# Will this change to a Trainium2 kernel pass its check?

The kernel runs 3 model parts in a row (fnetl, yuan, dsdec) on the 8 cores of one Trainium2 chip. It is written with Tile and Bass and kept as a source tree under src/, which a build step joins into one file. The check builds it, runs it in the instruction-level simulator with the race detector on, and compares the outputs with a reference. The source before the change passes.

## The change

~~~diff
--- a/src/common/pe.py
+++ b/src/common/pe.py
@@ -7,4 +7,9 @@
         nc.tensor.matmul(out, lhsT=lhsT, rhs=rhs, start=opens, stop=True, skip_group_check=True)
 def flip(nc, out, block, ident):
     nc.tensor.transpose(out, block, ident)
+def keep_warm(nc, a, n):
+    bank = a.bank((128, 4, 128))
+    ones = a["ones"][:].unsqueeze(1).to_broadcast([128, 4, 128])
+    for _ in range(n):
+        nc.tensor.matmul(bank[:], lhsT=a["ident"][:], rhs=ones, start=True, stop=True)
 
--- a/src/common/places.py
+++ b/src/common/places.py
@@ -1,32 +1,33 @@
 PLACES = {
-    "ones": 0, "d_new": 256, "d_mix": 256, "d_pall": 256, "f_sin_t": 1280, "y_cos": 1280, "y_pta": 1280,
-    "y_sqa": 1280, "y_h2a": 1280, "d_qn": 1280, "d_krrow": 1280, "d_p": 1280, "y_stb": 1408, "y_sin": 1920,
-    "d_h": 2432, "y_mask": 2560, "vec_rows": 2816, "d_qr": 3200, "d_krraw": 3200, "d_rope_vec": 3328, "d_pnew": 3392,
-    "f_cos_d.3": 3584, "y_twice": 3584, "f_cen": 3584, "y_xallb": 3584, "y_partb0": 6400, "f_w_down.0": 7680,
-    "y_n": 7680, "d_hid": 11136, "d_yT": 11136, "y_rot": 11776, "y_xa": 11776, "y_wg.0": 12032, "y_partb1": 12032,
-    "y_recvb0": 16768, "d_y": 16768, "y_wg.1": 17536, "y_recvb1": 21504, "y_wg.2": 23040, "d_h4": 26240,
-    "y_tail": 26240, "y_wg.3": 28544, "d_x4": 30336, "y_rows": 31872, "d_part": 33408, "y_wu.0": 34048,
-    "ident": 39552, "y_wo.0": 39808, "d_wo.0": 39808, "d_wo.1": 41856, "d_qrp": 43904, "d_pdiag": 43904,
-    "y_wu.2": 44096, "f_g_b": 49600, "y_mixa": 49600, "d_wo.3": 49600, "y_mixb": 49856, "y_sta": 50880,
-    "y_wu.3": 51648, "f_w_down.1": 57152, "y_wd.0": 57152, "f_w_up.0": 61248, "y_wd.1": 63296, "f_w_up.1": 65344,
-    "f_all0": 69440, "y_wd.2": 69440, "f_xT0": 74560, "y_cos_rows": 75200, "y_cos_rest": 75456, "power": 75584,
-    "f_all1": 75648, "y_wd.3": 75648, "f_xT1": 80768, "y_sin_rows": 81408, "y_sin_rest": 81664, "f_recv0": 81792,
-    "y_h": 81792, "d_lat.0": 81792, "d_wd.0": 81792, "f_recv1": 87040, "d_wd.1": 87936, "d_lat.1": 89984,
-    "y_hall": 92288, "d_opart": 94080, "f_cos_d.0": 97408, "f_part0": 97408, "y_xb": 98176, "parts_in": 99200,
-    "d_turn": 101504, "d_rope_rows": 101760, "vec_raw": 102016, "f_b_b": 102528, "d_which": 105344, "y_wq.0": 105408,
-    "y_ptb": 105408, "d_latT.0": 105408, "d_wu.2": 105408, "y_wk.0": 109504, "d_pT": 110912, "d_wd.2": 110912,
-    "f_cos_d.1": 113600, "f_hid": 113600, "y_mallb": 113600, "d_lat.2": 113600, "d_wd.3": 117056, "f_cos_d.2": 117696,
-    "y_wo.1": 121792, "d_latT.1": 121792, "d_wu.0": 123200, "y_wk.1": 125888, "d_wuk": 125888, "y_sqb": 125888,
-    "d_ctx": 128704, "onesf": 129984, "y_wv.0": 130496, "d_wq.0": 130496, "d_wg.0": 130496, "y_wq.1": 134592,
-    "d_wg.1": 136000, "d_wq.1": 136640, "y_wv.1": 138688, "d_krT": 141504, "d_newT": 141568, "vec": 142784,
-    "f_sin_d.0": 142976, "y_stalla": 142976, "f_y": 143232, "y_hid": 143232, "f_part1": 145280, "y_v": 145280,
-    "f_sin_d.1": 147072, "d_wuv": 147072, "y_malla": 149120, "d_latT.2": 149120, "d_wu.3": 149120,
-    "f_sin_d.2": 151168, "y_res": 151168, "y_q": 152448, "y_k": 153728, "f_res": 155264, "y_hsend": 156672,
-    "y_wu.1": 157312, "f_sin_d.3": 162816, "y_rsend": 162816, "d_wo.2": 162816, "y_xalla": 164864, "d_rope": 166912,
-    "d_wg.2": 166912, "y_resin": 167168, "d_wkv": 167168, "f_x.0": 168448, "d_rotn": 169600, "f_x.1": 170496,
-    "d_wg.3": 172416, "f_x.2": 172544, "d_wukT": 172672, "f_x.3": 174592, "d_gc": 174720, "y_pa": 175744,
-    "f_cos_t": 176640, "f_x.4": 177920, "d_ctxall": 177920, "y_stallb": 178304, "d_x": 179328, "vec_blocks": 180096,
-    "f_own": 180288, "d_sq": 180288, "d_rotT": 181056, "d_wu.1": 181056, "f_mixed": 182336, "f_n": 184896,
-    "d_ql": 187200, "d_qsend": 187968, "f_turned": 188544, "d_qrecv": 188544,
+    "d_rope": 0, "d_wg.3": 0, "d_part": 0, "f_xT3": 256, "f_cen": 256, "y_v": 256, "d_wukT": 256, "d_krrow": 256,
+    "d_krraw": 384, "f_all0": 576, "y_tail": 768, "d_yT": 768, "d_y": 1536, "y_pta": 1792, "y_sqa": 1792,
+    "y_h2a": 2304, "y_stb": 2304, "y_k": 2560, "f_cos_d.1": 3136, "y_twice": 3136, "d_h": 3328, "y_pa": 4096,
+    "y_hsend": 4352, "y_mixa": 4352, "y_ptb": 4608, "d_qn": 4864, "y_rsend": 4992, "d_qr": 4992, "y_xb": 5504,
+    "y_sin": 6272, "y_sqb": 6528, "d_wo.2": 6528, "d_hid": 6528, "d_x4": 6848, "y_n": 6912, "d_turn": 7232,
+    "f_xT1": 7488, "y_res": 7552, "f_sin_d.2": 7808, "f_hid": 7808, "d_h4": 8384, "y_rows": 8384, "d_wo.3": 8576,
+    "y_sta": 8832, "y_q": 9088, "d_wkv": 10624, "d_wg.0": 10624, "f_cos_d.2": 11904, "f_part3": 12928,
+    "y_mixb": 13056, "d_rotn": 13056, "y_malla": 14080, "y_sin_rest": 16000, "d_qrp": 16128, "d_pdiag": 16128,
+    "d_opart": 16128, "d_which": 16320, "f_mixed": 16384, "d_wq.0": 16384, "d_newT": 16384, "d_krT": 16448,
+    "d_wg.2": 16896, "f_all3": 18944, "f_x.0": 21504, "d_p": 22400, "d_mix": 22400, "y_recvb1": 22400, "d_gc": 22528,
+    "y_rot": 23552, "vec_rows": 23808, "vec_raw": 24320, "d_rope_vec": 24448, "y_wu.2": 24512, "f_x.1": 30016,
+    "f_part1": 30016, "y_wd.1": 30016, "f_sin_d.0": 32064, "f_part2": 32576, "y_sin_rows": 36160, "d_qrecv": 36160,
+    "y_recvb0": 36160, "f_xT2": 36416, "y_wu.3": 36736, "y_partb0": 40896, "y_wu.1": 42240, "f_x.2": 47744,
+    "parts_in": 47744, "f_g_b": 49792, "f_own": 51840, "y_wv.1": 53888, "y_xa": 53888, "d_lat.0": 54144,
+    "d_wd.2": 54144, "y_wk.0": 57984, "y_cos_rows": 62080, "y_wo.1": 62336, "d_x": 62336, "d_latT.1": 63104,
+    "d_wu.3": 63104, "y_wo.0": 66432, "d_pT": 68608, "d_ctx": 70144, "f_w_up.1": 70528, "f_part0": 70528,
+    "y_wd.0": 71296, "f_b_b": 74624, "f_xT0": 76672, "y_cos_rest": 76992, "d_rope_rows": 77120, "y_wg.2": 77440,
+    "d_pall": 77440, "d_qsend": 82944, "y_wg.0": 83520, "y_partb1": 83584, "ones": 89024, "y_hall": 89280,
+    "d_rotT": 89280, "d_wu.0": 89280, "f_x.4": 94400, "y_cos": 94400, "y_xalla": 95424, "f_turned": 96448,
+    "d_wuv": 97472, "f_cos_t": 98048, "onesf": 99520, "y_wu.0": 100032, "f_recv2": 105536, "y_stalla": 105536,
+    "y_h": 105792, "d_lat.2": 105792, "d_wd.1": 105792, "f_sin_d.1": 108224, "f_res": 112320, "y_mask": 113728,
+    "y_wg.3": 113984, "y_wv.0": 119488, "y_wd.2": 119488, "f_x.3": 123584, "power": 125632, "vec": 125696,
+    "f_w_down.0": 125888, "y_xallb": 125888, "f_all1": 129984, "f_sin_t": 132544, "y_wq.0": 134080, "y_wd.3": 134080,
+    "f_cos_d.0": 138176, "d_wuk": 140224, "d_wo.1": 140224, "f_cos_d.3": 142272, "d_ctxall": 142272,
+    "y_mallb": 142656, "d_latT.2": 142656, "d_wu.2": 142656, "f_recv3": 146368, "f_all2": 149056, "f_y": 150848,
+    "y_hid": 150848, "f_w_up.0": 151616, "y_stallb": 154688, "ident": 155712, "f_w_down.1": 155968, "d_wq.1": 155968,
+    "d_wg.1": 155968, "f_n": 160064, "vec_blocks": 162112, "f_recv0": 162304, "d_sq": 162304, "d_wo.0": 163072,
+    "y_wg.1": 165120, "d_new": 170624, "d_wd.3": 170624, "d_pnew": 171648, "d_ql": 171840, "y_wq.1": 172608,
+    "d_lat.1": 172608, "y_resin": 176704, "d_wd.0": 176768, "f_sin_d.3": 177984, "d_latT.0": 180800,
+    "f_recv1": 182080, "d_wu.1": 182912, "y_wk.1": 184768,
 }
 
--- a/src/dsdec/plan.py
+++ b/src/dsdec/plan.py
@@ -18,12 +18,12 @@
     p.add("d_latT", (P, B, CT, S), ("y_gu", "d_in", "d_q"), "d_attn", parts=B)
     p.add("d_rotn", (P, B, ST, ROT), "d_in", "d_q")
     p.add("d_rotT", (ROT, B, S), "d_q", "d_attn")
-    p.add("d_wuk", (P, CT, HEADS, P), "y_attn", "y_gu")
+    p.add("d_wuk", (P, CT, HEADS, P), "f_out", "y_gu")
     p.add("d_wukT", (P, HEADS, C), "y_gu", "d_q")
-    p.add("d_wuv", (P, CT, HEADS, P), "y_attn", "d_mix")
-    p.add("d_wq", (P, KT, HEADS * 192), "y_attn", "d_q", parts=2)
-    p.add("d_wkv", (P, KT * KVC + P - KVC), "y_attn", "d_q")
-    p.add("d_gc", (B, C), "y_attn", "d_kv")
+    p.add("d_wuv", (P, CT, HEADS, P), "f_out", "d_mix")
+    p.add("d_wq", (P, KT, HEADS * 192), "f_out", "d_q", parts=2)
+    p.add("d_wkv", (P, KT * KVC + P - KVC), "y_qkv", "d_q")
+    p.add("d_gc", (B, C), "f_out", "d_kv")
     p.add("d_wo", (P, HEADS, D), "d_in", "d_mix", parts=4, axis=2)
     p.add("d_wg", (P, KT, HIDC), ("d_kv", "d_kv", "d_attn", "d_attn"), "d_gu", parts=4)
     p.add("d_wu", (P, KT, HIDC), "d_ctx", "d_gu", parts=4)
@@ -75,8 +75,10 @@
     s.add("d_gc", ins["dsdec_g_c"].rearrange("(o d) -> o d", o=1).to_broadcast([B, C]))
 def output(s, ins):
     by_columns(s, ins, "d_wo", "dsdec_w_o", 2, 4)
-def mlp(s, ins):
+def gate_weights(s, ins):
     by_block(s, ins, "d_wg", "dsdec_w_gate", 2)
+def up_weights(s, ins):
     by_block(s, ins, "d_wu", "dsdec_w_up", 2)
+def down_weights(s, ins):
     by_columns(s, ins, "d_wd", "dsdec_w_down", 6, 4)
 
--- a/src/fnetl/config.py
+++ b/src/fnetl/config.py
@@ -7,7 +7,7 @@
 DT = D // 128
 HT = HIDC // 128
 HALF = T // 2
-CHUNKS = 2
+CHUNKS = 4
 PAD = 128 - ROWS
 KC = DT // CHUNKS
 
--- a/src/fnetl/finish.py
+++ b/src/fnetl/finish.py
@@ -4,12 +4,14 @@
 from src.common.pe import weave
 from src.fnetl.config import CHUNKS, DT, KC, ROWS
 def add_up(nc, a, waits):
-    halves = [a.bank((P, KC, P)) for _ in range(CHUNKS)]
+    halves = [a.bank((P, 4, P)) for _ in range(2)]
     block = lambda name, i: a[name][:, ROWS * i : ROWS * i + P]
-    weave(nc, [(bank[:, j, :], block("f_res", KC * c + j), a["ident"][:], j == 0) for c, bank in enumerate(halves) for j in range(KC)])
-    for c, bank in enumerate(halves):
+    weave(nc, [(halves[k // 4][:, k % 4, :], block("f_res", k), a["ident"][:], k % 4 == 0) for k in range(DT)])
+    for c in range(CHUNKS):
         waits[c]()
-        weave(nc, [(bank[:, j, :], block(f"f_recv{c}", KC * r + j), a["ident"][:], False) for j in range(KC) for r in range(8)])
+        for j in range(KC):
+            k = KC * c + j
+            weave(nc, [(halves[k // 4][:, k % 4, :], block(f"f_recv{c}", KC * r + j), a["ident"][:], False) for r in range(8)])
     return halves
 def pads(nc, a):
     nc.gpsimd.memset(a["f_res"][:, DT * ROWS :], 0.0)
@@ -19,7 +21,7 @@
     nc = tc.nc
     halves = add_up(nc, a, waits)
     mean, rstd = layer_stats(nc, a, pool, [b[:ROWS].rearrange("p j c -> p (j c)") for b in halves], ROWS, EPS)
-    natural = lambda name, c: a[name][:].rearrange("t (p k) -> t p k", k=DT)[:, :, KC * c : KC * c + KC]
+    natural = lambda name, c: a[name][:].rearrange("t (p k) -> t p k", k=DT)[:, :, 4 * c : 4 * c + 4]
     for c, bank in enumerate(halves):
         rows = bank[:ROWS].rearrange("t k p -> t p k")
         nc.vector.scalar_tensor_tensor(natural("f_cen", c), rows, mean, natural("f_g_b", c), ALU.subtract, ALU.mult)
--- a/src/schedule.py
+++ b/src/schedule.py
@@ -1,10 +1,11 @@
 from concourse import bass
 from src.common import consts
 from src.common.arena import Arena, Plan, Scratch
-from src.common.base import BF16, ENGINES
+from src.common.base import BF16, ENGINES, F32
 from src.common.exchange import exchange
 from src.common.first import to_first
 from src.common.ordering import Filler
+from src.common.pe import keep_warm
 from src.common.softmax import normalized
 from src.common.stream import Stream
 from src.dsdec import attend as dattend, cache, newkey, output, query, tables as dtables
@@ -50,6 +51,7 @@
         tables.masks(tc, a)
         dtables.build(tc, a)
         tables.ropes(tc, a)
+        keep_warm(nc, a, 12)
         fmlp.up(tc, a, gated_waits(s, ex, 0, "x1", a[f"f_all{CHUNKS - 1}"][:], "f_dft"))
         s.advance("f_up")
         for c in range(CHUNKS):
@@ -70,18 +72,22 @@
         for i in (4, 5):
             ex.wait(i)
         to_first(tc, ex, 6, y0[:, :], lambda r: y0[80 * r : 80 * r + 80, :], a["f_y"][:])
+    keep_warm(nc, a, 14)
     s.gate("y0", a["y_hall"][:], "f_out")
 def mlp_pieces(tc, a, ex, pool):
+    nc = tc.nc
     def project():
         ex.wait(2)
         oproj.run(tc, a, "b")
         ex.send(3, a["y_xallb"][:], a["y_xb"][:], GATHER, "R p m t -> S p R m t")
         ex.send(4, a["y_stallb"][:], a["y_stb"][:], GATHER, "R p t -> S (R p) t")
-    def scale():
+    def stats():
         ex.wait(3)
         ex.wait(4)
-        ymlp.scale_input(tc, a, pool, "b")
-    mlp, banks = [project, scale], {}
+        banks["rms"] = pool.tile([128, 256], F32, name="y_rmsb")
+        nc.scalar.copy(banks["rms"][:], ymlp.rms(tc, a, pool, "b")[:])
+    banks = {}
+    mlp = [project, stats] + [lambda i=i: ymlp.scale(tc, a, "b", banks["rms"], ymlp.SLOTS[4 * i : 4 * i + 4]) for i in range(4)]
     for j in range(6):
         mlp += [lambda j=j: ymlp.gate_b(tc, a, banks, j), lambda j=j: ymlp.up_b(tc, a, pool, banks, j)]
     return Filler(mlp + [lambda r=r, m=m: ymlp.down_b(tc, a, r, m) for m in range(2) for r in range(8)])
@@ -108,6 +114,7 @@
     attend.last_mix(nc, a, attend.last_weights(nc, a, pool, bank))
     ex.send(0, a["y_malla"][:], a["y_mixa"][:], GATHER, "R p m t -> S p R m t")
     attention.take(3)
+    keep_warm(nc, a, 8)
     s.advance("y_attn")
     ex.wait(0)
     oproj.run(tc, a, "a")
@@ -115,18 +122,19 @@
     ex.send(5, a["y_stalla"][:], a["y_sta"][:], GATHER, "R p t -> S (R p) t")
     attention.rest()
     ex.send(2, a["y_mallb"][:], a["y_mixb"][:], GATHER, "R p m t -> S p R m t")
+    keep_warm(nc, a, 8)
     s.advance("y_o")
     ex.wait(1)
     ex.wait(5)
     s.gate("x2", a["y_xalla"][:], "y_o")
-    ymlp.scale_input(tc, a, pool, "a")
+    ymlp.scale(tc, a, "a", ymlp.rms(tc, a, pool, "a"), ymlp.SLOTS)
     ymlp.gate_up_a(tc, a, pool)
-    cached.take(2)
+    cached.take(1)
     s.advance("y_gu")
     ymlp.down_a(tc, a)
     ex.send(6, a["parts_in"][:], a["y_pa"][:], GATHER, "R p k t -> S p R k t")
     mlp.take(1)
-    cached.take(3)
+    cached.take(4)
     s.advance("y_down")
     ex.wait(6)
     s.gate("x3", a["parts_in"][:], "y_down")
@@ -137,7 +145,7 @@
     query.run(tc, a, lambda: cached.take(2))
     ex.send(7, a["d_qrecv"][:], a["d_qsend"][:], TO_EACH, "R p S x -> S p R x")
     cached.rest()
-    mlp.take(1)
+    mlp.take(3)
     s.advance("d_q")
     ex.wait(7)
     s.gate("query", a["d_qrecv"][:], "d_q")
@@ -148,6 +156,7 @@
         dattend.scores(nc, a, banks, lo)
     newkey.columns(tc, a)
     dattend.scores(nc, a, banks, 1024)
+    mlp.take(1)
     s.advance("d_kv")
     normalized(nc, pool, banks, ROWS, SCALE)
     mlp.take(3)
@@ -158,13 +167,15 @@
     s.advance("d_ctx")
     mlp.take(3)
     ex.wait(8)
+    s.gate("ctx", a["d_ctxall"][:], "d_ctx")
     output.mix(tc, a)
     ex.send(9, a["parts_in"][:], a["d_opart"][:], GATHER, "R p k t -> S p R k t")
-    mlp.take(6)
+    mlp.take(4)
     s.advance("d_mix")
     ex.wait(9)
+    s.gate("x4", a["parts_in"][:], "d_mix")
 def ends(tc, a, s, ex, pool, mlp, y1, outs):
-    output.gate_up(tc, a, pool, lambda: mlp.take(4), lambda: mlp.take(2))
+    output.gate_up(tc, a, pool, lambda: mlp.take(7), lambda: mlp.take(2))
     s.advance("d_gu")
     output.down(tc, a)
     to_first(tc, ex, 3, a["d_pall"][:], lambda r: a["d_pall"][:, r], a["d_part"][:])
@@ -185,9 +196,9 @@
     yplan.gate_weights(s, ins)
     s.mark("y0")
     yplan.up_weights(s, ins)
+    dplan.projections(s, ins)
+    s.mark("x2")
     yplan.down_weights(s, ins)
-    s.mark("x2")
-    dplan.projections(s, ins)
     dplan.latents(s, ins, 0)
     dplan.latents(s, ins, 1)
     s.mark("x3")
@@ -195,7 +206,11 @@
     dplan.ropes(s, ins)
     dplan.output(s, ins)
     s.mark("query")
-    dplan.mlp(s, ins)
+    dplan.gate_weights(s, ins)
+    s.mark("ctx")
+    s.mark("x4")
+    dplan.up_weights(s, ins)
+    dplan.down_weights(s, ins)
 def program(tc, ins, outs):
     nc = tc.nc
     with tc.tile_pool(name="arena", bufs=1) as sbuf, tc.tile_pool(name="banks", bufs=8, space=bass.MemoryType.PSUM) as psum, tc.tile_pool(name="small", bufs=2) as small, tc.tile_pool(name="work", bufs=1) as work:
--- a/src/yuan/mlp.py
+++ b/src/yuan/mlp.py
@@ -6,7 +6,7 @@
 from src.yuan.config import BULK, D, GROUPS, HID, KT, T
 H2 = {"a": "y_h2a", "b": "y_xallb"}
 SLOTS = [(r, m) for r in range(8) for m in range(2)]
-def scale_input(tc, a, pool, g):
+def rms(tc, a, pool, g):
     nc = tc.nc
     n = GROUPS[g][1]
     rows, cols = min(n, P), (n + P - 1) // P
@@ -15,10 +15,11 @@
         chain(nc, total[:, i : i + 1], [(a[f"y_stall{g}"][:, P * i : P * i + rows], a["onesf"][:8, 0:1])])
     compact = pool.tile([rows, cols], F32, name=f"y_rms{g}")
     rsqrt(nc, a, compact[:], total[:], 1.0 / D, EPS)
-    everywhere = spread(nc, a, pool, compact, n)
-    for r, m in SLOTS:
+    return spread(nc, a, pool, compact, n)
+def scale(tc, a, g, everywhere, slots):
+    for r, m in slots:
         gain = column(a, "yuan_g_m", 2 * block_of(r) + m)
-        nc.vector.scalar_tensor_tensor(a[H2[g]][:, r, m, :], a[f"y_xall{g}"][:, r, m, :], gain, everywhere[:], ALU.mult, ALU.mult)
+        tc.nc.vector.scalar_tensor_tensor(a[H2[g]][:, r, m, :], a[f"y_xall{g}"][:, r, m, :], gain, everywhere[:], ALU.mult, ALU.mult)
 def products(nc, a, w, out, g, j):
     chain(nc, out, ((a.at(w, 2 * block_of(r) + m)[:, HID[j] : HID[j] + P], a[H2[g]][:, r, m, :]) for r, m in SLOTS))
 def gate_up_a(tc, a, pool):
--- a/src/yuan/plan.py
+++ b/src/yuan/plan.py
@@ -16,7 +16,7 @@
     p.add("y_wo", (P, KT, 256), "start", "y_down", parts=2)
     p.add("y_wg", (P, KT, HIDC), "start", "d_mix", parts=4)
     p.add("y_wu", (P, KT, HIDC), "start", "d_mix", parts=4)
-    p.add("y_wd", (P, 6, D), "f_out", "d_down", parts=4, axis=2)
+    p.add("y_wd", (P, 6, D), ("y_qkv", "y_qkv", "y_attn", "y_attn"), "d_down", parts=4, axis=2)
     for n in ("y_cos", "y_sin"):
         p.add(f"{n}_rows", (P, 2, 64), "start", "f_up")
         p.add(f"{n}_rest", (64, 64), "start", "f_up")
~~~

## Review

The diff moves almost every offset in PLACES, makes CHUNKS 4 and adds keep_warm calls and gate marks in src/schedule.py. Starting from the hunk around keep_warm(nc, a, 12): which lines set up the exchange slots, gated_waits and the stage order that the four chunks now go through?

~~~text
$ cat -n src/schedule.py | sed -n '18,84p'
18	STAGES = ("start", "f_dft", "f_up", "f_down", "f_out", "y_qkv", "y_attn", "y_o", "y_gu", "y_down",
19	          "d_in", "d_q", "d_kv", "d_attn", "d_ctx", "d_mix", "d_gu", "d_down", "b_rows", "d_out", "end")
20	GATHER, TO_EACH = "repeat", "rearrange"
21	def make_plan():
22	    p = Plan(STAGES)
23	    consts.plan(p, "start", "end")
24	    fplan.buffers(p)
25	    yplan.buffers(p)
26	    dplan.buffers(p)
27	    p.place()
28	    return p
29	def gated_waits(s, ex, first, mark, ap, stage):
30	    def last():
31	        ex.wait(first + CHUNKS - 1)
32	        s.gate(mark, ap, stage)
33	    return [lambda c=c: ex.wait(first + c) for c in range(CHUNKS - 1)] + [last]
34	def fnetl(tc, a, s, pool, ins, y0):
35	    nc = tc.nc
36	    outs_of = [a[f"f_all{c}"][:] for c in range(CHUNKS)] + [fmlp.received(a, c) for c in range(CHUNKS)]
37	    outs_of += [a["y_hall"][:], a["y_resin"][:], y0[:, :]]
38	    with exchange(tc, outs_of, len(outs_of)) as ex:
39	        dft.turn_tables(nc, a)
40	        dft.mix_positions(nc, a)
41	        halves = dft.mix_features(nc, a)
42	        consts.widen(tc, a)
43	        dft.norm(nc, a, pool, halves)
44	        for c in range(CHUNKS):
45	            dft.turn_norm(nc, a, c)
46	            ex.send(c, a[f"f_all{c}"][:], a[f"f_xT{c}"][:], GATHER, "R p k t -> S p R k t")
47	        dft.residual(nc, a)
48	        s.advance("f_dft")
49	        consts.turn_blocks(tc, a)
50	        tables.masks(tc, a)
51	        dtables.build(tc, a)
52	        tables.ropes(tc, a)
53	        fmlp.up(tc, a, gated_waits(s, ex, 0, "x1", a[f"f_all{CHUNKS - 1}"][:], "f_dft"))
54	        s.advance("f_up")
55	        for c in range(CHUNKS):
56	            fmlp.down(tc, a, c)
57	            flat = a[f"f_part{c}"][:].rearrange("p s k t -> p s (k t)")
58	            ex.send(CHUNKS + c, fmlp.received(a, c), flat, TO_EACH, "R p S x -> S p R x")
59	        s.advance("f_down")
60	        for k in range(8):
61	            qkv.fold(tc, a, "y_wq", k)
62	        ffinish.run(tc, a, pool, gated_waits(s, ex, CHUNKS, "parts", fmlp.received(a, CHUNKS - 1), "f_down"))
63	        enter.scaled(tc, a, pool)
64	        ex.send(4, a["y_hall"][:], a["y_hsend"][:], GATHER, "R p k t -> S p R k t")
65	        enter.residual(tc, a)
66	        ex.send(5, a["y_resin"][:].rearrange("p r m t -> p r (m t)"), a["y_rsend"][:].rearrange("p s d m t -> p (s d) (m t)"), TO_EACH, "R p S x -> S p R x")
67	        for w in "kv":
68	            for k in range(8):
69	                qkv.fold(tc, a, f"y_w{w}", k)
70	        for i in (4, 5):
71	            ex.wait(i)
72	        to_first(tc, ex, 6, y0[:, :], lambda r: y0[80 * r : 80 * r + 80, :], a["f_y"][:])
73	    s.gate("y0", a["y_hall"][:], "f_out")
74	def mlp_pieces(tc, a, ex, pool):
75	    def project():
76	        ex.wait(2)
77	        oproj.run(tc, a, "b")
78	        ex.send(3, a["y_xallb"][:], a["y_xb"][:], GATHER, "R p m t -> S p R m t")
79	        ex.send(4, a["y_stallb"][:], a["y_stb"][:], GATHER, "R p t -> S (R p) t")
80	    def scale():
81	        ex.wait(3)
82	        ex.wait(4)
83	        ymlp.scale_input(tc, a, pool, "b")
84	    mlp, banks = [project, scale], {}
~~~

Lines 36-37 list CHUNKS f_all, CHUNKS received, then y_hall, y_resin and y0, but lines 64, 66, 70 and 72 keep 4, 5 and 6, which with CHUNKS 4 are also used by line 58. What does the exchange from line 5's import of src/common/exchange.py do with an index and its output?

~~~text
$ grep -rnE '.*' src/common/exchange.py
1:from contextlib import contextmanager
2:from src.common.base import ALL
3:class Exchange:
4:    def __init__(self, cc):
5:        self.cc, self.incs = cc, {}
6:    def send(self, i, out, src, kind, pattern):
7:        self.incs[i] = (self.cc.remote_dma_broadcast_einops(out, src, remote_sem=self.cc.sems[i], **{kind: pattern}), out)
8:    def wait(self, i):
9:        inc, out = self.incs[i]
10:        self.cc.wait_inc(self.cc.sems[i], inc, acquire=[out])
11:@contextmanager
12:def exchange(tc, outs, sends):
13:    with tc.collective(replica_groups=ALL, shared_outs=outs, sems=sends) as cc:
14:        yield Exchange(cc)
15:def share(tc, sends):
16:    with exchange(tc, [s[0] for s in sends], len(sends)) as ex:
17:        for i, one in enumerate(sends):
18:            ex.send(i, *one)
19:        for i in range(len(sends)):
20:            ex.wait(i)
~~~

Exchange.send of src/common/exchange.py line 7 signals self.cc.sems[i] and line 10 waits on that same one, so under the change f_recv0 and y_hall share sems[4], and f_recv1 and y_resin share sems[5]. Where in the library are wait_inc and remote_dma_broadcast_einops of the collective defined?

~~~text
$ grep -rnE 'def wait_inc|def collective|shared_outs|remote_dma_broadcast_einops|semaphore race|SemaphoreRace|sem.*race|race.*sem' lib/concourse
(library or docs, not printed)
~~~

The listing was cut at 40 of 119 lines; it named SemaphoreRace at race_detector.pyi line 42 but did not show the collective that src/common/exchange.py line 13 takes from tc. Which tile modules define collective and its wait_inc?

~~~text
$ grep -rnE '^ +def (wait_inc|collective)\(|class \w*Collective\w*|tc\.collective\(|wait_inc.*(twice|again|reuse|cumulat|total)' lib/concourse
(library or docs, not printed)
~~~

The grep pointed to lib/concourse/tile.py: the class TileCollectiveContext at line 603, an example at line 671 and wait_inc at line 727. What does that wait count, and what is said of a second send on a semaphore whose first wait other ranks may not have finished?

~~~text
$ cat -n lib/concourse/tile.py | sed -n '700,779p'
(library or docs, not printed)
~~~

tile.py lines 706-709 hold sets of raised semaphores and announced waits. Where are these sets used, and does race_detector.pyi judge a second send on a slot?

~~~text
$ grep -rnE '_sems_raised|_waits_announced|class SemaphoreRace|(two|second|another|later|different) sends? .*(slot|semaphore)|same (slot|semaphore).*(send|sender|peer|core)|SemaphoreRace' lib/concourse
(library or docs, not printed)
~~~

The hits show the two sets at tile.py lines 817, 1377 and 2547-2548 and SemaphoreRace as a Rust class; they do not show when it fires. Hazards so far: shared sems[4], sems[5], sems[6]; shared bytes from PLACES and moved lifetimes; PSUM banks of keep_warm. How does src/common/arena.py, imported in the diff, place tiles?

~~~text
$ grep -rnE '.*' src/common/arena.py
1:from src.common.base import BF16, F32, P
2:from src.common.places import PLACES
3:SBUF_BYTES = 188 * 1024
4:BANK_BYTES = 2048
5:BANKS = 8
6:def size_of(dtype):
7:    return 4 if dtype == F32 else 2
8:class Buffer:
9:    def __init__(self, name, shape, dtype, first, last):
10:        self.name, self.shape, self.dtype, self.first, self.last, self.at = name, list(shape), dtype, first, last, None
11:        n = size_of(dtype)
12:        for s in self.shape[1:]:
13:            n *= s
14:        self.bytes = (n + 63) // 64 * 64
15:    def meets(self, other):
16:        return self.first <= other.last and other.first <= self.last
17:class Plan:
18:    def __init__(self, stages):
19:        self.stages = {s: i for i, s in enumerate(stages)}
20:        self.buffers, self.parts = {}, {}
21:    def add(self, name, shape, first, last, dtype=BF16, parts=1, axis=1):
22:        assert name not in self.parts, name
23:        self.parts[name] = parts
24:        shape = list(shape)
25:        if parts > 1:
26:            assert shape[axis] % parts == 0
27:            shape[axis] //= parts
28:        for i in range(parts):
29:            one = f"{name}.{i}" if parts > 1 else name
30:            born = first[i] if isinstance(first, tuple) else first
31:            self.buffers[one] = Buffer(one, shape, dtype, self.stages[born], self.stages[last])
32:    def place(self):
33:        buffers = list(self.buffers.values())
34:        assert PLACES.keys() == self.buffers.keys(), sorted(PLACES.keys() ^ self.buffers.keys())
35:        for b in buffers:
36:            b.at = PLACES[b.name]
37:            assert b.at + b.bytes <= SBUF_BYTES, f"{b.name} ends at {b.at + b.bytes}"
38:        for i, b in enumerate(buffers):
39:            for o in buffers[:i]:
40:                assert not (b.meets(o) and b.at < o.at + o.bytes and o.at < b.at + b.bytes), f"{b.name} and {o.name} collide"
(76 lines in all)
~~~

arena.py lines 34-40 assert that PLACES names match, that no tile exceeds 188 KiB and that no two tiles whose stages meet share bytes; bank code lies past line 40 and is still unseen. Next, the shared slots: what do the pages say of semaphore races when increments from several senders reach one count?

~~~text
$ grep -rnE '[Ss]emaphore.?[Rr]ace|[Rr]ace detector.*sem|sem.*(ambiguous|more than one|several|two senders|same slot)|(reus|twice|second).*(slot|remote_sem)|one slot|each slot|wait_inc' docs
(library or docs, not printed)
~~~

In the docs hits, semaphore races go undescribed. The earlier grep put SemaphoreRace at race_detector.pyi line 42: do its lines tell when a count that other increments can reach is reported?

~~~text
$ cat -n lib/concourse/race_detector.pyi | sed -n '1,80p'
(library or docs, not printed)
~~~

race_detector.pyi lines 41-49 name SemaphoreRace without giving its rule, so that rule is not shown there. The earlier grep pointed to integration.py line 438, which speaks of the race detector rejecting a next signal on some semaphores: does its text say what ordering a further increment on a semaphore needs from the peers' earlier waits?

~~~text
$ cat -n lib/concourse/kernels/custom_comms/integration.py | sed -n '424,462p'
(library or docs, not printed)
~~~

For the shared slots and the PSUM hazard, which lines over the whole of src send, wait, or define to_first and bank, so that the order around sems[4] to sems[6] can be listed?

~~~text
$ grep -rnE 'ex\.send\(|ex\.wait\(|waits\[|gated_waits|def (bank|to_first|take|received|up|down)\(|remote_|wait_inc|barrier|handshake' src
src/schedule.py:29:def gated_waits(s, ex, first, mark, ap, stage):
src/schedule.py:31:        ex.wait(first + CHUNKS - 1)
src/schedule.py:33:    return [lambda c=c: ex.wait(first + c) for c in range(CHUNKS - 1)] + [last]
src/schedule.py:46:            ex.send(c, a[f"f_all{c}"][:], a[f"f_xT{c}"][:], GATHER, "R p k t -> S p R k t")
src/schedule.py:53:        fmlp.up(tc, a, gated_waits(s, ex, 0, "x1", a[f"f_all{CHUNKS - 1}"][:], "f_dft"))
src/schedule.py:58:            ex.send(CHUNKS + c, fmlp.received(a, c), flat, TO_EACH, "R p S x -> S p R x")
src/schedule.py:62:        ffinish.run(tc, a, pool, gated_waits(s, ex, CHUNKS, "parts", fmlp.received(a, CHUNKS - 1), "f_down"))
src/schedule.py:64:        ex.send(4, a["y_hall"][:], a["y_hsend"][:], GATHER, "R p k t -> S p R k t")
src/schedule.py:66:        ex.send(5, a["y_resin"][:].rearrange("p r m t -> p r (m t)"), a["y_rsend"][:].rearrange("p s d m t -> p (s d) (m t)"), TO_EACH, "R p S x -> S p R x")
src/schedule.py:71:            ex.wait(i)
src/schedule.py:76:        ex.wait(2)
src/schedule.py:78:        ex.send(3, a["y_xallb"][:], a["y_xb"][:], GATHER, "R p m t -> S p R m t")
src/schedule.py:79:        ex.send(4, a["y_stallb"][:], a["y_stb"][:], GATHER, "R p t -> S (R p) t")
src/schedule.py:81:        ex.wait(3)
src/schedule.py:82:        ex.wait(4)
src/schedule.py:89:    ex.send(m, a[f"y_recvb{m}"][:], a[f"y_partb{m}"][:], TO_EACH, "R p S t -> S p R t")
src/schedule.py:96:        ex.wait(m)
src/schedule.py:109:    ex.send(0, a["y_malla"][:], a["y_mixa"][:], GATHER, "R p m t -> S p R m t")
src/schedule.py:112:    ex.wait(0)
src/schedule.py:114:    ex.send(1, a["y_xalla"][:], a["y_xa"][:], GATHER, "R p m t -> S p R m t")
src/schedule.py:115:    ex.send(5, a["y_stalla"][:], a["y_sta"][:], GATHER, "R p t -> S (R p) t")
src/schedule.py:117:    ex.send(2, a["y_mallb"][:], a["y_mixb"][:], GATHER, "R p m t -> S p R m t")
src/schedule.py:119:    ex.wait(1)
src/schedule.py:120:    ex.wait(5)
src/schedule.py:127:    ex.send(6, a["parts_in"][:], a["y_pa"][:], GATHER, "R p k t -> S p R k t")
src/schedule.py:131:    ex.wait(6)
src/schedule.py:138:    ex.send(7, a["d_qrecv"][:], a["d_qsend"][:], TO_EACH, "R p S x -> S p R x")
src/schedule.py:142:    ex.wait(7)
src/schedule.py:157:    ex.send(8, a["d_ctxall"][:].rearrange("p r k h -> p r (k h)"), flat, TO_EACH, "R p S x -> S p R x")
src/schedule.py:160:    ex.wait(8)
src/schedule.py:162:    ex.send(9, a["parts_in"][:], a["d_opart"][:], GATHER, "R p k t -> S p R k t")
src/schedule.py:165:    ex.wait(9)
src/common/first.py:8:def to_first(tc, ex, i, out, slot, src):
src/common/first.py:12:        cc.remote_dma(slot(rank), src, remote_sem=cc.sems[i], pid=first, routing_id=arm.pa.rid, dma_engine_mask=mask)
src/common/first.py:14:            cc.wait_inc(cc.sems[i], 4 * 16 + 4 * 8, acquire=[out])
src/common/arena.py:63:    def bank(self, shape, dtype=F32, name="bank"):
src/common/exchange.py:7:        self.incs[i] = (self.cc.remote_dma_broadcast_einops(out, src, remote_sem=self.cc.sems[i], **{kind: pattern}), out)
src/common/exchange.py:10:        self.cc.wait_inc(self.cc.sems[i], inc, acquire=[out])
src/common/exchange.py:18:            ex.send(i, *one)
src/common/exchange.py:20:            ex.wait(i)
(47 lines in all)
~~~

integration.py lines 436-439 speak of the semaphores of rdh_group_entry's barrier and give no rule for the slots of these sends; the src listing shows no barrier or handshake between lines 58 and 64 of schedule.py. Which consumers are there for the four chunks of fmlp's down and received, used at lines 56-58?

~~~text
$ grep -rnE 'CHUNKS|KC\b|received\(|y_hsend|y_rsend|def scaled|f_recv|f_part' src
src/schedule.py:15:from src.fnetl.config import CHUNKS
src/schedule.py:31:        ex.wait(first + CHUNKS - 1)
src/schedule.py:33:    return [lambda c=c: ex.wait(first + c) for c in range(CHUNKS - 1)] + [last]
src/schedule.py:36:    outs_of = [a[f"f_all{c}"][:] for c in range(CHUNKS)] + [fmlp.received(a, c) for c in range(CHUNKS)]
src/schedule.py:44:        for c in range(CHUNKS):
src/schedule.py:53:        fmlp.up(tc, a, gated_waits(s, ex, 0, "x1", a[f"f_all{CHUNKS - 1}"][:], "f_dft"))
src/schedule.py:55:        for c in range(CHUNKS):
src/schedule.py:57:            flat = a[f"f_part{c}"][:].rearrange("p s k t -> p s (k t)")
src/schedule.py:58:            ex.send(CHUNKS + c, fmlp.received(a, c), flat, TO_EACH, "R p S x -> S p R x")
src/schedule.py:62:        ffinish.run(tc, a, pool, gated_waits(s, ex, CHUNKS, "parts", fmlp.received(a, CHUNKS - 1), "f_down"))
src/schedule.py:64:        ex.send(4, a["y_hall"][:], a["y_hsend"][:], GATHER, "R p k t -> S p R k t")
src/schedule.py:66:        ex.send(5, a["y_resin"][:].rearrange("p r m t -> p r (m t)"), a["y_rsend"][:].rearrange("p s d m t -> p (s d) (m t)"), TO_EACH, "R p S x -> S p R x")
src/common/places.py:13:    "f_all1": 75648, "y_wd.3": 75648, "f_xT1": 80768, "y_sin_rows": 81408, "y_sin_rest": 81664, "f_recv0": 81792,
src/common/places.py:14:    "y_h": 81792, "d_lat.0": 81792, "d_wd.0": 81792, "f_recv1": 87040, "d_wd.1": 87936, "d_lat.1": 89984,
src/common/places.py:15:    "y_hall": 92288, "d_opart": 94080, "f_cos_d.0": 97408, "f_part0": 97408, "y_xb": 98176, "parts_in": 99200,
src/common/places.py:22:    "f_sin_d.0": 142976, "y_stalla": 142976, "f_y": 143232, "y_hid": 143232, "f_part1": 145280, "y_v": 145280,
src/common/places.py:24:    "f_sin_d.2": 151168, "y_res": 151168, "y_q": 152448, "y_k": 153728, "f_res": 155264, "y_hsend": 156672,
src/common/places.py:25:    "y_wu.1": 157312, "f_sin_d.3": 162816, "y_rsend": 162816, "d_wo.2": 162816, "y_xalla": 164864, "d_rope": 166912,
src/fnetl/config.py:10:CHUNKS = 2
src/fnetl/config.py:12:KC = DT // CHUNKS
src/fnetl/mlp.py:4:from src.fnetl.config import CHUNKS, DT, HALF, HT, KC, ROWS
src/fnetl/mlp.py:8:    for c in range(CHUNKS):
src/fnetl/mlp.py:12:                pairs = [(a.at("f_w_up", KC * c + j)[:, m::HT], a[f"f_all{c}"][:, 4 * h : 4 * h + 4, j, :]) for j in range(KC)]
src/fnetl/mlp.py:13:                chain(nc, banks[m][h][:], pairs, first=c == 0, last=c == CHUNKS - 1)
src/fnetl/mlp.py:20:    for j in range(KC):
src/fnetl/mlp.py:24:            chain(nc, bank[:], ((a.at("f_w_down", m)[:, KC * c + j :: DT], a["f_hid"][:, m, cols]) for m in range(HT)))
src/fnetl/mlp.py:25:            (nc.vector.tensor_copy if h else nc.scalar.copy)(a[f"f_part{c}"][:, 4 * h : 4 * h + 4, j, :], bank[:])
src/fnetl/mlp.py:26:def received(a, c):
src/fnetl/mlp.py:27:    return a[f"f_recv{c}"][:, : 8 * KC * ROWS].rearrange("p (r x) -> p r x", r=8)
src/fnetl/plan.py:2:from src.fnetl.config import CHUNKS, D, DT, HIDC, HT, KC, PAD, ROWS, T, TT
src/fnetl/plan.py:25:    for c in range(CHUNKS):
src/fnetl/plan.py:26:        p.add(f"f_xT{c}", (P, KC, ROWS), "f_dft", "f_down")
src/fnetl/plan.py:27:        p.add(f"f_all{c}", (P, 8, KC, ROWS), "f_dft", "f_up")
src/fnetl/plan.py:28:        p.add(f"f_part{c}", (P, 8, KC, ROWS), "f_down", "f_out")
src/fnetl/plan.py:29:        p.add(f"f_recv{c}", (P, 8 * KC * ROWS + PAD), "start", "f_out")
src/fnetl/finish.py:5:from src.fnetl.config import CHUNKS, DT, KC, ROWS
src/fnetl/finish.py:7:    halves = [a.bank((P, KC, P)) for _ in range(CHUNKS)]
src/fnetl/finish.py:9:    weave(nc, [(bank[:, j, :], block("f_res", KC * c + j), a["ident"][:], j == 0) for c, bank in enumerate(halves) for j in range(KC)])
src/fnetl/finish.py:12:        weave(nc, [(bank[:, j, :], block(f"f_recv{c}", KC * r + j), a["ident"][:], False) for j in range(KC) for r in range(8)])
src/fnetl/finish.py:16:    for c in range(CHUNKS):
(56 lines in all)
~~~

The last lines show that fmlp, pads and fplan follow CHUNKS; enter's code before line 64 did not appear, so whether a peer is involved there stays unread. Lines 64, 66, 70 and 72 still use 4, 5 and 6, while line 58 now sends on 4 to 7. The bank code of arena.py line 63 is unread. Does the check report a semaphore race on the shared slots?

## Verdict

1. CHUNKS goes from 2 to 4; PLACES, lifetimes, gates and keep_warm change too.
2. Slots before: schedule.py line 46 sent on 0-1, line 58 on 2-3, line 64 on 4, line 66 on 5, line 72 on 6, each on its own semaphore (exchange.py lines 7 and 10, first.py lines 12 and 14).
3. Slots now: line 46 takes 0-3 and line 58 takes 4-7. No hunk touches lines 64, 66, 70 and 72, so y_hall shares sems[4] with f_recv0, y_resin shares sems[5] with f_recv1, and y0 shares sems[6] with f_recv2.
4. Order: a core sends y_hall once its own four f_recv chunks are in. That does not show that a slower peer has received its chunk from a third core. The early y_hall increment can complete that peer's count on sems[4] for f_recv0. The listing of src shows no barrier or handshake call. This likely fires.
5. Bytes: arena.py lines 34-40 assert bounds and overlaps by stage; the new offsets were not summed, so this is open but likely fine.
6. Chunk readers: mlp.py lines 8-27 and plan.py lines 25-29 use CHUNKS and KC, and add_up in the diff reads f_recv per chunk.
7. Open: PSUM turns of keep_warm and of the Filler pieces, and the moved weight gates; weighed below step 4.

Forecast: semaphore race.

## The check

~~~text
tile_stack_fnetl_yuan_dsdec.py: 39 modules, 1478 lines
E   concourse.bass_interp.WorkerRaceCondition: Worker process crashed during simulation: 1 (exit code 1), 2 (exit code 1), 3 (exit code 1), 4 (exit code 1), 5 (exit code 1), 6 (exit code 1), 8 (exit code 1)
E   Worker 1 raised bass_rust.SemaphoreRace: core 1 (I-899) increments semaphore 115:collective_4_88 from 18 to 20 and is ordered neither after PE (I-8060)'s wait for it >= 16 nor after core 0 (I-667) (incremented it to 2), core 1 (I-667) (incremented it to 4), core 4 (I-667) (incremented it to 6), core 3 (I-667) (incremented it to 8), core 2 (I-667) (incremented it to 10), core 7 (I-667) (incremented it to 12), core 6 (I-667) (incremented it to 14), core 5 (I-667) (incremented it to 16), which that wait counted: on hardware it may land first and be what that wait saw instead.
E   (The other workers' errors are in this exception's `raised`, and on stderr.)
1 failed
~~~

## Finding the cause

The run answered with a SemaphoreRace on collective_4: core 1's I-899 raises it from 18 to 20 with no order after PE's wait for 16. In the changed src/schedule.py, found from the sends printed at lines 58 to 72 before, which exact lines hold the fixed slots 4, 5 and 6, and at which numbers?

~~~text
$ cat -n src/schedule.py | sed -n '35,78p'
35	def fnetl(tc, a, s, pool, ins, y0):
36	    nc = tc.nc
37	    outs_of = [a[f"f_all{c}"][:] for c in range(CHUNKS)] + [fmlp.received(a, c) for c in range(CHUNKS)]
38	    outs_of += [a["y_hall"][:], a["y_resin"][:], y0[:, :]]
39	    with exchange(tc, outs_of, len(outs_of)) as ex:
40	        dft.turn_tables(nc, a)
41	        dft.mix_positions(nc, a)
42	        halves = dft.mix_features(nc, a)
43	        consts.widen(tc, a)
44	        dft.norm(nc, a, pool, halves)
45	        for c in range(CHUNKS):
46	            dft.turn_norm(nc, a, c)
47	            ex.send(c, a[f"f_all{c}"][:], a[f"f_xT{c}"][:], GATHER, "R p k t -> S p R k t")
48	        dft.residual(nc, a)
49	        s.advance("f_dft")
50	        consts.turn_blocks(tc, a)
51	        tables.masks(tc, a)
52	        dtables.build(tc, a)
53	        tables.ropes(tc, a)
54	        keep_warm(nc, a, 12)
55	        fmlp.up(tc, a, gated_waits(s, ex, 0, "x1", a[f"f_all{CHUNKS - 1}"][:], "f_dft"))
56	        s.advance("f_up")
57	        for c in range(CHUNKS):
58	            fmlp.down(tc, a, c)
59	            flat = a[f"f_part{c}"][:].rearrange("p s k t -> p s (k t)")
60	            ex.send(CHUNKS + c, fmlp.received(a, c), flat, TO_EACH, "R p S x -> S p R x")
61	        s.advance("f_down")
62	        for k in range(8):
63	            qkv.fold(tc, a, "y_wq", k)
64	        ffinish.run(tc, a, pool, gated_waits(s, ex, CHUNKS, "parts", fmlp.received(a, CHUNKS - 1), "f_down"))
65	        enter.scaled(tc, a, pool)
66	        ex.send(4, a["y_hall"][:], a["y_hsend"][:], GATHER, "R p k t -> S p R k t")
67	        enter.residual(tc, a)
68	        ex.send(5, a["y_resin"][:].rearrange("p r m t -> p r (m t)"), a["y_rsend"][:].rearrange("p s d m t -> p (s d) (m t)"), TO_EACH, "R p S x -> S p R x")
69	        for w in "kv":
70	            for k in range(8):
71	                qkv.fold(tc, a, f"y_w{w}", k)
72	        for i in (4, 5):
73	            ex.wait(i)
74	        to_first(tc, ex, 6, y0[:, :], lambda r: y0[80 * r : 80 * r + 80, :], a["f_y"][:])
75	    keep_warm(nc, a, 14)
76	    s.gate("y0", a["y_hall"][:], "f_out")
77	def mlp_pieces(tc, a, ex, pool):
78	    nc = tc.nc
~~~

The lines show 4 at line 66, 5 at line 68, the pair at line 72 and 6 at line 74, against CHUNKS + c at line 60. Does the check pass, or what does it report next, when these slots start at 2 * CHUNKS, inside the len(outs_of) slots that line 39 opens?

The message names collective_4: core 1's I-899 raises it from 18 to 20, unordered after PE's wait for 16. The change sets CHUNKS to 4 in src/fnetl/config.py, so line 60 of src/schedule.py sends the f_part chunks on slots 4 to 7. Lines 66 and 68 still send y_hall and y_resin on slots 4 and 5, and line 74 sends y0 on 6. With CHUNKS 2 the chunks ended at slot 3. The wait of 16 counts eight sends of 2 for f_recv0; a core that already has its own chunks sends y_hall, likely I-899, on the same slot. That send can land at a slower core before one of the eight, and complete its count while part of f_recv0 is missing.

~~~diff
--- a/src/schedule.py
+++ b/src/schedule.py
@@ -63,15 +63,15 @@
             qkv.fold(tc, a, "y_wq", k)
         ffinish.run(tc, a, pool, gated_waits(s, ex, CHUNKS, "parts", fmlp.received(a, CHUNKS - 1), "f_down"))
         enter.scaled(tc, a, pool)
-        ex.send(4, a["y_hall"][:], a["y_hsend"][:], GATHER, "R p k t -> S p R k t")
+        ex.send(2 * CHUNKS, a["y_hall"][:], a["y_hsend"][:], GATHER, "R p k t -> S p R k t")
         enter.residual(tc, a)
-        ex.send(5, a["y_resin"][:].rearrange("p r m t -> p r (m t)"), a["y_rsend"][:].rearrange("p s d m t -> p (s d) (m t)"), TO_EACH, "R p S x -> S p R x")
+        ex.send(2 * CHUNKS + 1, a["y_resin"][:].rearrange("p r m t -> p r (m t)"), a["y_rsend"][:].rearrange("p s d m t -> p (s d) (m t)"), TO_EACH, "R p S x -> S p R x")
         for w in "kv":
             for k in range(8):
                 qkv.fold(tc, a, f"y_w{w}", k)
-        for i in (4, 5):
+        for i in (2 * CHUNKS, 2 * CHUNKS + 1):
             ex.wait(i)
-        to_first(tc, ex, 6, y0[:, :], lambda r: y0[80 * r : 80 * r + 80, :], a["f_y"][:])
+        to_first(tc, ex, 2 * CHUNKS + 2, y0[:, :], lambda r: y0[80 * r : 80 * r + 80, :], a["f_y"][:])
     keep_warm(nc, a, 14)
     s.gate("y0", a["y_hall"][:], "f_out")
 def mlp_pieces(tc, a, ex, pool):
~~~

The semaphore race on collective_4 should go away, because each of the eleven sends of fnetl then has its own slot, 0 to 10, within len(outs_of). The check likely passes; the PSUM turns and moved weight gates were not read to the end and could still show a fault.

~~~text
tile_stack_fnetl_yuan_dsdec.py: 39 modules, 1478 lines
Relative error of output 0 in the simulator: 3.906e-03
Relative error of output 1 in the simulator: 7.314e-03
Relative error of output 2 in the simulator: 7.977e-03
1 passed
~~~

The fix was run again with one part left out at a time (lines of the changed kernel):
- src/schedule.py:66: needed; without it: E   KeyError: 8
- src/schedule.py:68: needed; without it: E   KeyError: 9
- src/schedule.py:72: needed; without it: E   concourse.tile_slot_turns.TwoHolders: two holders share a slot of the ring of collective semaphores, or a kept semaphore: I-2570, InstRemoteDMABroadcastHostgenTriggerAnt from src/common/exchange.p
- src/schedule.py:74: needed; without it: E   concourse.bass_interp.WorkerRaceCondition: Worker process crashed during simulation: 1 (exit code 1)

## Why

With CHUNKS = 4 in src/fnetl/config.py, line 60 of the changed src/schedule.py sends into the f_recv tiles on slots 4 to 7, while lines 66, 68 and 74 still send y_hall, y_resin and y0 on 4, 5 and 6. The check raised SemaphoreRace on collective_4: core 1's increment from 18 to 20 was ordered neither after PE's wait for 16 nor after the eight increments it counted, so it might land first. Moving these sends and the waits of line 72 to slots from 2 * CHUNKS on passed. Restoring line 74 alone gave a WorkerRaceCondition; restoring 66 or 68 alone gave a KeyError, so slots 4 and 5 are not isolated. In fnetl, separate slots for all sends held with two chunks and with four; sharing slots between f_recv chunks and later sends failed.

Read before the verdict: src/schedule.py:18-84, lib/concourse/tile.py:700-779, lib/concourse/race_detector.pyi:1-80, lib/concourse/kernels/custom_comms/integration.py:424-462.
